# Will this change to a Trainium2 kernel pass its check?

The kernel runs 3 model parts in a row (bertb, ebf, cerebras) on the 8 cores of one Trainium2 chip. It is written with Tile and Bass and kept as a source tree under src/, which a build step joins into one file. The check builds it, runs it in the instruction-level simulator with the race detector on, and compares the outputs with a reference. The source before the change passes.

## The change

~~~diff
--- a/src/bertb/ffn.py
+++ b/src/bertb/ffn.py
@@ -96,20 +96,18 @@
             if h == 23 or (h % 6 == 5 and i == ORDER[1]):
                 op.then_inc(s.pe, 1)
     return n._replace(pe=n.pe + 29, act=n.act + 24)
-def norm_m(k, n):
+def norm_m(k, n, i, pe):
     nc, s, t = k.nc, k.s, k.t
+    m = TILES[i][1]
+    col = lambda c: t["stat"][0:m, 16 * i + c : 16 * i + c + 1]
+    ps, tmp = pair(k, 4 + 2 * i, m), t["tmp"][0:m, i, :]
     nc.vector.wait_ge(s.first["bcast"], 32)
-    for o, i in enumerate(ORDER):
-        m = TILES[i][1]
-        dve, pool = n.dve + 5 * o, n.pool + 2 * o
-        col = lambda c: t["stat"][0:m, 16 * i + c : 16 * i + c + 1]
-        ps, tmp = pair(k, 4 + 2 * i, m), t["tmp"][0:m, i, :]
-        nc.vector.wait_ge(s.pe, n.pe - 1 + o)
-        norm.stats(nc, s, dve, pool, ps, t["stat"], m, 16 * i, EPS, t["par"], shift=False)
-        nc.vector.wait_ge(s.dve, dve + 3)
-        nc.vector.scalar_tensor_tensor(halves(tmp), ps, col(norm.MEAN), halves(t["gm_bm"][0:m, 0, :]), ALU.subtract, ALU.mult).then_inc(s.dve, 1)
-        nc.vector.wait_ge(s.dve, dve + 4)
-        nc.vector.wait_ge(s.pool, pool + 2)
-        nc.vector.scalar_tensor_tensor(t["y0"][0:m, i, :], tmp, col(norm.RSTD), t["gm_bm"][0:m, 1, :], ALU.mult, ALU.add).then_inc(s.dve, 1)
-    return n._replace(dve=n.dve + 10, pool=n.pool + 4)
+    nc.vector.wait_ge(s.pe, pe)
+    norm.stats(nc, s, n.dve, n.pool, ps, t["stat"], m, 16 * i, EPS, t["par"], shift=False)
+    nc.vector.wait_ge(s.dve, n.dve + 3)
+    nc.vector.scalar_tensor_tensor(halves(tmp), ps, col(norm.MEAN), halves(t["gm_bm"][0:m, 0, :]), ALU.subtract, ALU.mult).then_inc(s.dve, 1)
+    nc.vector.wait_ge(s.dve, n.dve + 4)
+    nc.vector.wait_ge(s.pool, n.pool + 2)
+    nc.vector.scalar_tensor_tensor(t["y0"][0:m, i, :], tmp, col(norm.RSTD), t["gm_bm"][0:m, 1, :], ALU.mult, ALU.add).then_inc(s.dve, 1)
+    return n._replace(dve=n.dve + 5, pool=n.pool + 2)
 
--- a/src/ebf/attend.py
+++ b/src/ebf/attend.py
@@ -2,6 +2,7 @@
 from src.common import stream
 from src.common.mm import accumulate
 from src.common.types import ACT, ALU, AX
+from src.ebf import conv
 from src.ebf.config import HEAD, HEADS, LOC
 def rows_of(tensor, head):
     return tensor[64 * (head % 2) : 64 * (head % 2) + 64]
@@ -37,47 +38,69 @@
     ).then_inc(att["ex"], 1)
 def turn(k, n, h):
     nc, att, t = k.nc, k.s.att, k.t
+    copied = "rc" if h % 2 else "mx"
     nc.tensor.wait_ge(att["ex"], ATT["ex"] + h + 1)
     if h >= 2:
-        nc.tensor.wait_ge(att["mx"], ATT["mx"] + h - 1)
+        nc.tensor.wait_ge(att[copied], ATT[copied] + h // 2)
     for g in range(6):
         op = nc.tensor.transpose(k.arena.bank16(4 + h % 2, 128, 128, 128 * g), t["prob"][:, h % 2, 128 * g : 128 * g + 128], t["ident"][:])
     op.then_inc(att["st"], 1)
-    nc.vector.wait_ge(att["st"], ATT["st"] + h + 1)
+def copy(k, n, h):
+    engine = k.nc.scalar if h % 2 else k.nc.vector
+    att, t = k.s.att, k.t
+    engine.wait_ge(att["st"], ATT["st"] + h + 1)
     if h >= 2:
-        nc.vector.wait_ge(att["av"], ATT["av"] + h - 1)
-    nc.vector.tensor_copy(t["probT"][:, h % 2].rearrange("p g q -> p (g q)"), k.arena.bank16(4 + h % 2, 128, 768)).then_inc(att["mx"], 1)
+        engine.wait_ge(att["av"], ATT["av"] + h - 1)
+    dst, src = t["probT"][:, h % 2].rearrange("p g q -> p (g q)"), k.arena.bank16(4 + h % 2, 128, 768)
+    if h % 2:
+        k.nc.scalar.copy(dst, src).then_inc(att["rc"], 1)
+    else:
+        k.nc.vector.tensor_copy(dst, src).then_inc(att["mx"], 1)
 def product(k, n, h):
     nc, s, att, t = k.nc, k.s, k.s.att, k.t
     if h in (0, 6):
         nc.tensor.wait_ge(s.rx[f"val{h // 6}"], 16)
-    nc.tensor.wait_ge(att["mx"], ATT["mx"] + h + 1)
+    copied = "rc" if h % 2 else "mx"
+    nc.tensor.wait_ge(att[copied], ATT[copied] + h // 2 + 1)
     ps = k.arena.bank(6, 128, HEAD, HEAD * h)
     accumulate(nc, ps, [(t["probT"][:, h % 2, g, :], t["value_all"][:, g, HEAD * h : HEAD * h + HEAD]) for g in range(6)]).then_inc(att["av"], 1)
 def emit(k, n):
     nc, s, att, t = k.nc, k.s, k.s.att, k.t
-    nc.tensor.wait_ge(s.dve, n.dve)
     nc.tensor.wait_ge(s.act, n.act)
     nc.vector.memset(t["prob"][96:128], 0.0).then_inc(s.dve, 1)
     nc.scalar.wait_ge(s.dve, n.dve + 1)
+    nc.tensor.wait_ge(s.dve, n.dve + 1)
     score(k, n, 0)
     score(k, n, 1)
     exponential(k, n, 0)
     for h in range(HEADS):
         if h + 1 < HEADS:
             exponential(k, n, h + 1)
-        turn(k, n, h)
         if h + 2 < HEADS:
             score(k, n, h + 2)
+        if h == 1:
+            conv.taps(k, n.pe, n.dve + 1, 0, 7)
+        elif h == 3:
+            conv.taps(k, n.pe + 2, n.dve + 2, 1, 7)
+        elif h == 5:
+            conv.taps(k, n.pe + 3, n.dve + 3, 2, 7)
+        elif h == 7:
+            conv.project(k, n.pe + 4, n.dve + 4, 0, 7)
+        turn(k, n, h)
+        copy(k, n, h)
+        if h == 8:
+            nc.tensor.wait_ge(s.dve, n.dve + 7)
         if h:
             product(k, n, h - 1)
     product(k, n, HEADS - 1)
     sums = t["max_sum"][:, 12:24]
     nc.vector.wait_ge(att["ex"], ATT["ex"] + HEADS)
     nc.vector.reciprocal(sums, sums).then_inc(s.dve, 1)
-    nc.vector.wait_ge(s.dve, n.dve + 2)
+    nc.vector.wait_ge(s.dve, n.dve + 8)
     nc.vector.wait_ge(att["av"], ATT["av"] + HEADS)
     mix = k.arena.bank(6, LOC, 768).rearrange("p (h e) -> p h e", h=HEADS)
-    nc.vector.tensor_tensor(t["mixn"][0:LOC, :].rearrange("p (h e) -> p h e", h=HEADS), mix, sums.unsqueeze(2).broadcast_to([LOC, HEADS, HEAD]), ALU.mult).then_inc(s.dve, 1)
-    return n._replace(pe=n.pe + 2, dve=n.dve + 3)
+    each = sums.unsqueeze(2).broadcast_to([LOC, HEADS, HEAD])
+    nc.vector.tensor_tensor(t["mixn"][0:LOC, :].rearrange("p (h e) -> p h e", h=HEADS), mix, each, ALU.mult).then_inc(s.dve, 1)
+    conv.project(k, n.pe + 6, n.dve + 9, 1, 5)
+    return n._replace(pe=n.pe + 7, dve=n.dve + 12)
 
--- a/src/ebf/conv.py
+++ b/src/ebf/conv.py
@@ -1,46 +1,31 @@
 from src.common import stream
 from src.common.mm import accumulate, cols
-from src.common.types import ACT, ALU
+from src.common.types import ALU
 from src.common.vec import column
 from src.ebf.config import MID, NEAR, TAPS
-def taps(k, n):
+def taps(k, pe, dve, g, bank):
     nc, s, t = k.nc, k.s, k.t
-    nc.tensor.wait_ge(s.dve, n.dve)
-    nc.tensor.wait_ge(s.pool, n.pool)
-    nc.vector.wait_ge(s.act, n.act)
-    for g in range(3):
-        if g == 2:
-            nc.tensor.wait_ge(s.dve, n.dve + 1)
-        for c in range(4 * g, 4 * g + 4):
-            u = t["uT"][:, c, :].rearrange("p (g q) -> p g q", g=3)
-            ps = k.arena.bank(6 + g % 2, 128, MID, MID * (c % 4))
-            op = accumulate(nc, ps, [(t["dg7"][:, c, j, :], u[:, :, j : j + NEAR]) for j in range(TAPS)])
-        op.then_inc(s.pe, 1)
-        nc.vector.wait_ge(s.pe, n.pe + g + 1)
-        chunks = slice(4 * g, 4 * g + 4)
-        a = t["aT"][:, chunks, :].rearrange("p c (g q) -> p c g q", g=3)[:, :, :, 3:37]
-        conv = k.arena.bank(6 + g % 2, 128, 4 * MID).rearrange("p (c g q) -> p c g q", c=4, g=3)
-        nc.vector.tensor_tensor(t["gated"][:, chunks, :].rearrange("p c (g q) -> p c g q", g=3), a, conv, ALU.mult).then_inc(s.dve, 1)
-    return n._replace(pe=n.pe + 3, dve=n.dve + 3)
-def project(k, n):
+    nc.tensor.wait_ge(s.dve, dve)
+    for c in range(4 * g, 4 * g + 4):
+        u = t["uT"][:, c, :].rearrange("p (g q) -> p g q", g=3)
+        op = accumulate(nc, k.arena.bank(bank, 128, MID, MID * (c % 4)), [(t["dg7"][:, c, j, :], u[:, :, j : j + NEAR]) for j in range(TAPS)])
+    op.then_inc(s.pe, 1)
+    nc.vector.wait_ge(s.pe, pe + 1)
+    chunks = slice(4 * g, 4 * g + 4)
+    a = t["aT"][:, chunks, :].rearrange("p c (g q) -> p c g q", g=3)[:, :, :, 3:37]
+    conv = k.arena.bank(bank, 128, 4 * MID).rearrange("p (c g q) -> p c g q", c=4, g=3)
+    nc.vector.tensor_tensor(t["gated"][:, chunks, :].rearrange("p c (g q) -> p c g q", g=3), a, conv, ALU.mult).then_inc(s.dve, 1)
+def project(k, pe, dve, g, bank):
     nc, s, t = k.nc, k.s, k.t
     bias = cols(t["vec"], column("ebf_b_out"), 6)
+    nc.tensor.wait_ge(s.dve, dve)
     for b in range(2):
         stream.arrived(nc.tensor, s, k.u[f"ebf_out{b}"])
-    nc.tensor.wait_ge(s.dve, n.dve)
-    nc.tensor.wait_ge(s.act, n.act)
-    for m in range(6):
-        if m >= 4:
-            nc.tensor.wait_ge(s.act if m % 2 else s.dve, (n.act if m % 2 else n.dve) + m // 2 - 1)
-        ps = k.arena.bank(m % 4, 128, MID)
+    for m in range(3 * g, 3 * g + 3):
         w = lambda c: k.u[f"ebf_out{c // 6}"].tensor[:, c % 6, 128 * m : 128 * m + 128]
-        accumulate(nc, ps, [(w(c), t["gated"][:, c, :]) for c in range(12)]).then_inc(s.pe, 1)
-        dst = t["pairT"][:, 6 + m, :]
-        if m % 2:
-            nc.scalar.wait_ge(s.pe, n.pe + m + 1)
-            nc.scalar.activation(out=dst, in_=ps, func=ACT.Identity, bias=bias[m]).then_inc(s.act, 1)
-        else:
-            nc.vector.wait_ge(s.pe, n.pe + m + 1)
-            nc.vector.tensor_scalar(dst, ps, bias[m], None, ALU.add).then_inc(s.dve, 1)
-    return n._replace(pe=n.pe + 6, dve=n.dve + 3, act=n.act + 3)
+        op = accumulate(nc, k.arena.bank(bank, 128, MID, MID * (m % 3)), [(w(c), t["gated"][:, c, :]) for c in range(12)])
+    op.then_inc(s.pe, 1)
+    nc.vector.wait_ge(s.pe, pe + 1)
+    for m in range(3 * g, 3 * g + 3):
+        nc.vector.tensor_scalar(t["pairT"][:, 6 + m, :], k.arena.bank(bank, 128, MID, MID * (m % 3)), bias[m], None, ALU.add).then_inc(s.dve, 1)
 
--- a/src/ebf/gate.py
+++ b/src/ebf/gate.py
@@ -4,7 +4,7 @@
 from src.common.vec import column
 from src.ebf.config import CH, EPS, LOC
 ORDER = tuple(range(12, 24)) + tuple(range(12))
-SUM_AT = 18
+SUM_AT, VAR_AT = 13, 20
 def up(k, n):
     nc, s, t = k.nc, k.s, k.t
     bias = cols(t["vec"], column("ebf_b_in"), 24)
@@ -12,6 +12,8 @@
         if i == SUM_AT:
             sum_channels(k, n)
             center(k, n)
+        if i == VAR_AT:
+            variance(k, n)
         w = k.u[f"ebf_in{h // 6}"]
         if h % 6 == 0:
             stream.arrived(nc.tensor, s, w)
@@ -22,11 +24,12 @@
             nc.tensor.wait_ge(s.act, n.act)
         ps = k.arena.bank(i % 4, 128, LOC)
         accumulate(nc, ps, [(w.tensor[:, c, 128 * (h % 6) : 128 * (h % 6) + 128], t["hgT"][:, c, :]) for c in range(6)]).then_inc(s.pe, 1)
-        nc.scalar.wait_ge(s.pe, n.pe + i + 1 + (i >= SUM_AT))
+        nc.scalar.wait_ge(s.pe, n.pe + i + 1 + (i >= SUM_AT) + (i >= VAR_AT))
         dst = t["uT"][:, h - 12, :] if h >= 12 else t["aT"][:, h, :]
         nc.scalar.activation(out=dst, in_=ps, func=ACT.Gelu_apprx_tanh, bias=bias[h]).then_inc(s.act, 1)
-    scale(k, n)
-    return n._replace(pe=n.pe + 27, act=n.act + 24, dve=n.dve + 20, pool=n.pool + 1)
+    nc.tensor.wait_ge(s.dve, n.dve + 5)
+    accumulate(nc, k.arena.bank(4, 128, LOC), [(t["ones_f"][0:LOC, :], t["diag_g"][:])]).then_inc(s.pe, 1)
+    return n._replace(pe=n.pe + 27, act=n.act + 24, dve=n.dve + 5, pool=n.pool + 1)
 def sum_channels(k, n):
     k.nc.tensor.wait_ge(k.s.act, n.act + 12)
     ones = k.t["ones"][:, 0:128]
@@ -41,27 +44,31 @@
     nc.vector.tensor_tensor(t["cT"][:], t["uT"][:], everywhere(t["mean_g"][:]), ALU.subtract).then_inc(s.dve, 1)
     nc.vector.wait_ge(s.dve, n.dve + 2)
     nc.vector.tensor_tensor(t["sq"][:], t["cT"][:], t["cT"][:], ALU.mult).then_inc(s.dve, 1)
-def scale(k, n):
+def variance(k, n):
     nc, s, t = k.nc, k.s, k.t
     nc.tensor.wait_ge(s.dve, n.dve + 3)
     var = k.arena.bank(5, LOC, 1)
     accumulate(nc, var, [(t["sq"][:, c, :], t["ones"][:, 0:1]) for c in range(12)]).then_inc(s.pe, 1)
-    nc.vector.wait_ge(s.pe, n.pe + 26)
+    nc.vector.wait_ge(s.pe, n.pe + VAR_AT + 2)
     nc.vector.tensor_scalar(t["var_g"][:, 0:1], var, 1.0 / CH, EPS, ALU.mult, ALU.add).then_inc(s.dve, 1)
     nc.gpsimd.wait_ge(s.dve, n.dve + 4)
     nc.gpsimd.tensor_tensor(t["var_g"][:, 1:2], t["var_g"][:, 0:1], t["par"][0:LOC, 4:5], ALU.pow).then_inc(s.pool, 1)
     nc.vector.wait_ge(s.pool, n.pool + 1)
     nc.vector.tensor_scalar(t["diag_g"][:], t["ident"][0:LOC, 0:LOC], t["var_g"][:, 1:2], None, ALU.mult).then_inc(s.dve, 1)
-    nc.tensor.wait_ge(s.dve, n.dve + 5)
-    rstd = k.arena.bank(4, 128, LOC)
-    accumulate(nc, rstd, [(t["ones_f"][0:LOC, :], t["diag_g"][:])]).then_inc(s.pe, 1)
-    nc.vector.wait_ge(s.pe, n.pe + 27)
-    nc.vector.tensor_tensor(t["cT"][:], t["cT"][:], everywhere(rstd), ALU.mult).then_inc(s.dve, 1)
+def scale(k, n):
+    nc, s, t = k.nc, k.s, k.t
+    nc.vector.wait_ge(s.pe, n.pe)
+    nc.vector.tensor_tensor(t["cT"][:], t["cT"][:], everywhere(k.arena.bank(4, 128, LOC)), ALU.mult).then_inc(s.dve, 1)
     gain, bias = cols(t["vec"], column("ebf_g_s"), 12), cols(t["vec"], column("ebf_b_s"), 12)
-    nc.vector.wait_ge(s.dve, n.dve + 6)
-    for c in range(12):
+    nc.vector.wait_ge(s.dve, n.dve + 1)
+    nc.scalar.wait_ge(s.dve, n.dve + 1)
+    for c in range(7):
         nc.vector.tensor_scalar(t["uT"][:, c, :], t["cT"][:, c, :], gain[c], bias[c], ALU.mult, ALU.add).then_inc(s.dve, 1)
-    nc.vector.wait_ge(s.dve, n.dve + 18)
+    for c in range(7, 12):
+        nc.scalar.activation(out=t["uT"][:, c, :], in_=t["cT"][:, c, :], func=ACT.Identity, bias=bias[c], scale=gain[c]).then_inc(s.act, 1)
+    nc.vector.wait_ge(s.dve, n.dve + 8)
+    nc.vector.wait_ge(s.act, n.act + 5)
     for side, edge in ((2, slice(0, 4)), (3, slice(LOC - 4, LOC))):
         nc.vector.tensor_scalar(t["uT"][:, :, edge], t["uT"][:, :, edge], t["par"][:, side : side + 1], None, ALU.mult).then_inc(s.dve, 1)
+    return n._replace(dve=n.dve + 10, act=n.act + 5)
 
--- a/src/ebf/merge.py
+++ b/src/ebf/merge.py
@@ -8,7 +8,7 @@
     nc, s, t = k.nc, k.s, k.t
     w = k.u["ebf_o"]
     bias = cols(t["vec"], column("ebf_b_o"), 6)
-    nc.tensor.wait_ge(s.dve, n.dve)
+    nc.tensor.wait_ge(s.dve, n.dve - 3)
     for c in range(6):
         op = nc.tensor.transpose(k.arena.bank16(c // 3, 128, LOC, LOC * (c % 3)), t["mixn"][0:LOC, 128 * c : 128 * c + 128], t["ident"][0:LOC, 0:LOC])
         if c % 3 == 2:
--- a/src/ebf/norm_in.py
+++ b/src/ebf/norm_in.py
@@ -5,10 +5,10 @@
 def emit(k, n):
     nc, s, t = k.nc, k.s, k.t
     x = t["y0"][0:LOC, 1, :]
-    nc.vector.wait_ge(s.dve, n.dve - 5)
-    norm.stats(nc, s, n.dve, n.pool, halves(x), t["stat"], LOC, 0, EPS, t["par"])
+    nc.vector.wait_ge(s.dve, n.dve)
+    norm.stats(nc, s, n.dve, n.pool, halves(x), t["stat"], LOC, 16, EPS, t["par"])
     nc.scalar.wait_ge(s.pool, n.pool + 3)
-    norm.normalize(nc, s, t["xhat"][:], x, t["stat"], LOC, 0)
+    norm.normalize(nc, s, t["xhat"][:], x, t["stat"], LOC, 16)
     nc.tensor.wait_ge(s.act, n.act + 1)
     transpose.to_psum(nc, s, k.arena, t["xhat"], t["ident"], LOC, (0, 1))
     nc.vector.wait_ge(s.pe, n.pe + 1)
--- a/src/ebf/plan.py
+++ b/src/ebf/plan.py
@@ -7,12 +7,10 @@
 PE_NORM = before.PE_END
 PE_KEYS = PE_NORM + 2
 PE_VALUES = PE_KEYS + 6
-PE_QUERIES = PE_VALUES + 2
-PE_GATE = PE_QUERIES + 6
-PE_CONV = PE_GATE + 27
-PE_GATE_OUT = PE_CONV + 3
-PE_ATTEND = PE_GATE_OUT + 6
-PE_PROJECT = PE_ATTEND + 2
+PE_GATE = PE_VALUES + 2
+PE_QUERIES = PE_GATE + 27
+PE_ATTEND = PE_QUERIES + 6
+PE_PROJECT = PE_ATTEND + 7
 PE_MERGE = PE_PROJECT + 8
 PE_NORM_M = PE_MERGE + 4
 PE_UP = PE_NORM_M + 2
@@ -68,17 +66,17 @@
     rows = lambda name, r0, r1: ins[f"ebf_w_{name}"][r0:r1, :].rearrange("(k p) n -> p k n", p=128)
     out = [
         Unit("ebf_k", [128, 6, D], by_chunks(w("k", 0, D), 3), PE_VALUES),
-        Unit("ebf_v", [128, 6, D], by_chunks(w("v", 0, D), 3), PE_QUERIES),
-        Unit("ebf_q", [128, 6, D], by_chunks(w("q", 0, D), 3), PE_GATE),
+        Unit("ebf_v", [128, 6, D], by_chunks(w("v", 0, D), 3), PE_GATE),
     ]
-    for b, done in ((2, 6), (3, 12), (0, 18), (1, 25)):
+    for b, done in ((2, 6), (3, 12), (0, 19), (1, 26)):
         out.append(Unit(f"ebf_in{b}", [128, 6, D], by_chunks(w("in", D * b, D * b + D), 3), PE_GATE + done))
-    for b in range(2):
-        out.append(Unit(f"ebf_out{b}", [128, 6, D], by_chunks(rows("out", D * b, D * b + D), 3), PE_ATTEND))
+    out.append(Unit("ebf_q", [128, 6, D], by_chunks(w("q", 0, D), 3), PE_ATTEND))
     for b in range(2):
         window = lambda q: bass.AP(pbpad, pid * -32 + (736 - 256 * (2 - q) + 6 * b * PB), [[1, 40], [PB, 6], [1, D]])
         parts = [(slice(40 * q, 40 * q + 40), window(q)) for q in range(3)]
-        out.append(Unit(f"ebf_bias{b}", [LOC, 6, D], parts[0:2], PE_ATTEND + b + 1, parts[2]))
+        out.append(Unit(f"ebf_bias{b}", [LOC, 6, D], parts[0:2], PE_ATTEND + 2 + 4 * b, parts[2]))
+    for b in range(2):
+        out.append(Unit(f"ebf_out{b}", [128, 6, D], by_chunks(rows("out", D * b, D * b + D), 3), PE_PROJECT))
     out.append(Unit("ebf_o", [128, 6, D], by_chunks(w("o", 0, D), 3), PE_MERGE))
     for b in range(2):
         out.append(Unit(f"ebf_merge{b}", [128, 6, D], by_chunks(rows("merge", D * b, D * b + D), 3), PE_NORM_M))
--- a/src/ebf/project.py
+++ b/src/ebf/project.py
@@ -32,14 +32,14 @@
     nc.vector.tensor_copy(t["ha_own"][:].rearrange("p c (g q) -> p c g q", g=3), t["haT"][:].rearrange("p c (g q) -> p c g q", g=3)[:, :, :, 4:36]).then_inc(s.dve, 1)
     nc.tensor.wait_ge(s.dve, n.dve + 1)
     for b in range(2):
-        ps = pair(k.arena, 4, OWN)[:, b]
+        ps = pair(k.arena, 6, OWN)[:, b]
         part = slice(384 * b, 384 * b + 384)
         accumulate(nc, ps, [(t["ones"][0:1, 0:OWN], t["rows1"][0:1, B_V + 384 * b : B_V + 384 * b + 384])], stop=False)
         accumulate(nc, ps, [(t["ha_own"][:, c, :], w.tensor[:, c, part]) for c in range(6)], start=False).then_inc(s.pe, 1)
     nc.vector.wait_ge(s.pe, n.pe + 1)
-    nc.vector.tensor_copy(t["value_own"][:, 0:384], pair(k.arena, 4, OWN)[:, 0]).then_inc(s.dve, 1)
+    nc.vector.tensor_copy(t["value_own"][:, 0:384], pair(k.arena, 6, OWN)[:, 0]).then_inc(s.dve, 1)
     nc.scalar.wait_ge(s.pe, n.pe + 2)
-    nc.scalar.copy(t["value_own"][:, 384:], pair(k.arena, 4, OWN)[:, 1]).then_inc(s.act, 1)
+    nc.scalar.copy(t["value_own"][:, 384:], pair(k.arena, 6, OWN)[:, 1]).then_inc(s.act, 1)
     return n._replace(pe=n.pe + 2, dve=n.dve + 2, act=n.act + 1)
 def send(k, n):
     nc, s, t = k.nc, k.s, k.t
@@ -62,10 +62,10 @@
     bias = cols(t["vec"], column("ebf_b_q"), 6)
     for m in range(6):
         if m >= 2:
-            nc.tensor.wait_ge(s.dve, n.dve + m - 1)
+            nc.tensor.wait_ge(s.act, n.act + m - 1)
         ps = k.arena.bank(6 + m % 2, 128, LOC)
         accumulate(nc, ps, [(w.tensor[:, c, 128 * m : 128 * m + 128], t["haT"][:, c, :]) for c in range(6)]).then_inc(s.pe, 1)
-        nc.vector.wait_ge(s.pe, n.pe + m + 1)
-        nc.vector.tensor_scalar(t["qT"][:, m, :], ps, bias[m], 0.125, ALU.add, ALU.mult).then_inc(s.dve, 1)
-    return n._replace(pe=n.pe + 6, dve=n.dve + 6)
+        nc.scalar.wait_ge(s.pe, n.pe + m + 1)
+        nc.scalar.activation(out=t["qT"][:, m, :], in_=ps, func=ACT.Identity, bias=bias[m], scale=0.125).then_inc(s.act, 1)
+    return n._replace(pe=n.pe + 6, act=n.act + 6)
 
--- a/src/ebf/taps.py
+++ b/src/ebf/taps.py
@@ -4,8 +4,10 @@
 def gate(k, n):
     k.nc.gpsimd.wait_ge(k.s.dve, n.dve)
     k.nc.gpsimd.wait_ge(k.s.pool, n.pool)
+    b_q = k.t["vec"][:, column("ebf_b_q") : column("ebf_b_q") + 6]
+    k.nc.gpsimd.tensor_scalar(b_q, b_q, 0.125, None, ALU.mult).then_inc(k.s.pool, 1)
     diagonals(k, "dg7", column("ebf_taps"), 7)
-    return n._replace(pool=n.pool + 12)
+    return n._replace(pool=n.pool + 13)
 def merge(k, n):
     mid = k.t["vec"][:, column("ebf_merge_taps") + 12 : column("ebf_merge_taps") + 24]
     k.nc.gpsimd.tensor_scalar(mid, mid, 1.0, None, ALU.add).then_inc(k.s.pool, 1)
--- a/src/schedule.py
+++ b/src/schedule.py
@@ -13,7 +13,7 @@
 from src.common.kernel import Kernel
 from src.common.types import BF16, Counts
 from src.ebf import attend as ebf_attend
-from src.ebf import conv, gate, hand, merge, mlp, norm_in, taps
+from src.ebf import gate, hand, merge, mlp, norm_in, taps
 from src.ebf import load as ebf_load
 from src.ebf import output as ebf_output
 from src.ebf import plan as ebf_plan
@@ -63,28 +63,27 @@
     n = ffn.project(k, n)
     nc.sync.wait_ge(s.pe, n.pe)
     ebf_load.rows(k)
-    stream.load(nc, s, [u for u in k.u.values() if bertb_plan.PE_OUT < u.after <= ebf_plan.PE_CONV])
+    stream.load(nc, s, [u for u in k.u.values() if bertb_plan.PE_OUT < u.after <= ebf_plan.PE_ATTEND])
     n = ffn.norm_a(k, n)
     before_up = n
     ffn.up(k, n)
     n = ffn.down(k, before_up)
-    n = ffn.norm_m(k, n)
-    n = taps.select(k, n)
-    return n
+    n = ffn.norm_m(k, n, 1, bertb_plan.PE_END - 1)
+    return taps.select(k, n)
 def ebf(k, n, pid):
     n = norm_in.emit(k, n)
     n = ebf_project.keys(k, n)
     n = ebf_project.values(k, n)
     ebf_project.send(k, n)
+    n = ffn.norm_m(k, n, 0, bertb_plan.PE_END)
     output.send(k, n)
+    n = gate.up(k, n)
+    n = gate.scale(k, n)
     n = ebf_project.queries(k, n)
-    n = gate.up(k, n)
-    n = conv.taps(k, n)
+    n = ebf_attend.emit(k, n)
     k.nc.sync.wait_ge(k.s.dve, n.dve)
     cer_load.rows(k, pid)
-    stream.load(k.nc, k.s, [u for u in k.u.values() if u.after > ebf_plan.PE_CONV])
-    n = conv.project(k, n)
-    n = ebf_attend.emit(k, n)
+    stream.load(k.nc, k.s, [u for u in k.u.values() if u.after > ebf_plan.PE_ATTEND])
     n = merge.project(k, n)
     n = merge.emit(k, n)
     n = mlp.norm_m(k, n)
~~~

## Review

The diff renumbers the PE_ counts in src/ebf/plan.py, moves queries behind gate, and gives ebf_q, ebf_bias and ebf_out new release counts and order. Which tiles, memory placements and weight units does this file fix, and which counts guard each unit?

~~~text
$ cat -n src/ebf/plan.py | sed -n '1,80p'
1	from concourse import bass
2	from src.bertb import plan as before
3	from src.common import arena as A
4	from src.common.stream import Unit, by_chunks
5	from src.common.types import BF16, F32
6	from src.ebf.config import D, LOC, MID, OWN
7	PE_NORM = before.PE_END
8	PE_KEYS = PE_NORM + 2
9	PE_VALUES = PE_KEYS + 6
10	PE_QUERIES = PE_VALUES + 2
11	PE_GATE = PE_QUERIES + 6
12	PE_CONV = PE_GATE + 27
13	PE_GATE_OUT = PE_CONV + 3
14	PE_ATTEND = PE_GATE_OUT + 6
15	PE_PROJECT = PE_ATTEND + 2
16	PE_MERGE = PE_PROJECT + 8
17	PE_NORM_M = PE_MERGE + 4
18	PE_UP = PE_NORM_M + 2
19	PE_DOWN = PE_UP + 12
20	PE_HAND = PE_DOWN + 1
21	PE_END = PE_HAND + 1
22	B_V, B_MERGE, B_DOWN = 0, 768, 1536
23	PB = 1552
24	def tensors(arena):
25	    diagonals = A.table(arena, A.DIAG, A.WORK, [("dg7", [128, 12, 7, 128], BF16, 0), ("dg3", [128, 12, 3, 128], BF16, 21504)])
26	    return diagonals | A.table(
27	        arena, A.WORK, A.END,
28	        [
29	            ("rows1", [1, 2304], BF16, 0),
30	            ("mixn", [128, D], BF16, 4608),
31	            ("mixT1", [128, 6, LOC], BF16, 6144),
32	            ("aT", [128, 12, LOC], BF16, 9632),
33	            ("uT", [128, 12, LOC], BF16, 12512),
34	            ("cT", [128, 12, LOC], BF16, 15392),
35	            ("sq", [128, 12, LOC], BF16, 18272),
36	            ("mean_g", [128, LOC], F32, 21152),
37	            ("var_g", [LOC, 2], F32, 21632),
38	            ("diag_g", [LOC, LOC], F32, 27840),
39	            ("gated", [128, 12, MID], BF16, 22112),
40	            ("pairT", [128, 12, MID], BF16, 24576),
41	            ("mT", [128, 12, OWN], BF16, 15392),
42	            ("ones_f", [128, 128], F32, 27328),
43	            ("prob", [128, 2, D], BF16, 29344),
44	            ("probT", [128, 2, 6, 128], BF16, 32416),
45	            ("key_all", [128, 8, 6, OWN], BF16, 35648),
46	            ("value_all", [128, 6, D], BF16, 44864),
47	            ("xhat", [LOC, D], BF16, 54080),
48	            ("haT", [128, 6, LOC], BF16, 55616),
49	            ("hgT", [128, 6, LOC], BF16, 57056),
50	            ("key_own", [128, 6, OWN], BF16, 58496),
51	            ("value_own", [OWN, D], BF16, 59648),
52	            ("qT", [128, 6, LOC], BF16, 61184),
53	            ("x2", [OWN, D], BF16, 62720),
54	            ("xhat2", [OWN, D], BF16, 64256),
55	            ("h2T", [128, 6, OWN], BF16, 65792),
56	            ("hid1T", [128, 12, OWN], BF16, 66944),
57	            ("y1", [OWN, D], BF16, 61184),
58	            ("hand_all", [128, 8, 6, 32], BF16, 69248),
59	            ("max_sum", [LOC, 24], F32, 27232),
60	            ("sel", [LOC, OWN], BF16, 27040),
61	            ("ha_own", [128, 6, OWN], BF16, 66944),
62	            ("xhat3", [32, D], BF16, 54080),
63	            ("hand_own", [128, 6, 32], BF16, 58496),
64	        ],
65	    )
66	def units(ins, pbpad, pid):
67	    w = lambda name, c0, c1: ins[f"ebf_w_{name}"][:, c0:c1].rearrange("(k p) n -> p k n", p=128)
68	    rows = lambda name, r0, r1: ins[f"ebf_w_{name}"][r0:r1, :].rearrange("(k p) n -> p k n", p=128)
69	    out = [
70	        Unit("ebf_k", [128, 6, D], by_chunks(w("k", 0, D), 3), PE_VALUES),
71	        Unit("ebf_v", [128, 6, D], by_chunks(w("v", 0, D), 3), PE_QUERIES),
72	        Unit("ebf_q", [128, 6, D], by_chunks(w("q", 0, D), 3), PE_GATE),
73	    ]
74	    for b, done in ((2, 6), (3, 12), (0, 18), (1, 25)):
75	        out.append(Unit(f"ebf_in{b}", [128, 6, D], by_chunks(w("in", D * b, D * b + D), 3), PE_GATE + done))
76	    for b in range(2):
77	        out.append(Unit(f"ebf_out{b}", [128, 6, D], by_chunks(rows("out", D * b, D * b + D), 3), PE_ATTEND))
78	    for b in range(2):
79	        window = lambda q: bass.AP(pbpad, pid * -32 + (736 - 256 * (2 - q) + 6 * b * PB), [[1, 40], [PB, 6], [1, D]])
80	        parts = [(slice(40 * q, 40 * q + 40), window(q)) for q in range(3)]
~~~

Lines 26-65 place ebf tiles in the WORK area as byte offsets (key_all at 35648, value_all at 44864, xhat at 54080); lines 70-77 free each unit at a PE count. The file imports bertb's plan at line 2. The diff delays norm_m of tile 0 past ebf's values, so where do tmp, gm_bm, y0 and PE_END of bertb lie?

~~~text
$ cat -n src/bertb/plan.py | sed -n '1,75p'
1	from concourse import bass
2	from src.bertb.config import D, HALF, LOC, T
3	from src.common import arena as A
4	from src.common.stream import Unit, by_chunks
5	from src.common.types import BF16, F32
6	PAD = T + 8
7	def tensors(arena):
8	    first = [
9	        ("xs", [128, 10, D], BF16, 0),
10	        ("xT", [128, 6, PAD], BF16, 15360),
11	        ("wkqv", [128, 3, 6, 192], BF16, 30816),
12	        ("ka", [128, T], BF16, 42336),
13	        ("kb", [128, T], BF16, 44896),
14	        ("qa", [128, T], BF16, 47456),
15	        ("qbn", [64, PAD], BF16, 50016),
16	        ("qb", [128, 8 * HALF], BF16, 52608),
17	        ("vab", [128, 10, 2, 128], BF16, 54080),
18	        ("recv", [128, 8, LOC], BF16, 59200),
19	        ("rows0", [1, 2112], BF16, 62144),
20	        ("own", [120, 2, D], BF16, 67136),
21	        ("gm_bm", [120, 2, D], BF16, 70208),
22	        ("pm", [128, 8], F32, 73280),
23	        ("nm", [128, 16], BF16, 73312),
24	        ("y0", [120, 2, D], BF16, 73568),
25	    ]
26	    over_xs = [
27	        ("pt", [128, 4, 512], BF16, 0),
28	        ("mixa", [64, PAD], BF16, 4096),
29	        ("send", [128, 8, LOC], BF16, 6688),
30	        ("rinv", [64, 512], F32, 9632),
31	        ("kept", [64, 2, 480], F32, 11680),
32	    ]
33	    ffn = [
34	        ("zhat", [120, 2, D], BF16, 15360),
35	        ("x1T", [128, 6, LOC], BF16, 18432),
36	        ("hidT", [128, 24, LOC], BF16, 20640),
37	        ("tmp", [120, 2, D], F32, 29472),
38	    ]
39	    return A.table(arena, A.WORK, A.END, first + over_xs + ffn)
40	PE_PROJECT, PE_VEC, PE_ATTEND, PE_OUT, PE_NORM, PE_UP, PE_DOWN, PE_END = 0, 16, 19, 22, 24, 28, 52, 57
41	ATT = {"sc": 32, "mx": 32, "nm": 16, "rw": 16, "rc": 5, "st": 50, "ex": 50, "av": 50, "mv": 5}
42	B_KQV, B_O, B_DOWN = 0, 576, 1344
43	def units(ins):
44	    wo, up, down = ins["bertb_w_o"], ins["bertb_w_up"], ins["bertb_w_down"]
45	    lo, hi = slice(0, 64), slice(64, 128)
46	    out = []
47	    for h in range(2):
48	        a = bass.AP(wo, 128 * h * D, [[D, 64], [192 * D, 4], [1, D]])
49	        b = bass.AP(wo, 64 * D, [[D, 64], [192 * D, 4], [1, D]])
50	        out.append(Unit(f"bertb_wo{h}", [128, 4, D], [(lo, a), (hi, b)], PE_NORM))
51	    for b in range(4):
52	        src = up[:, 768 * b : 768 * b + 768].rearrange("(k p) n -> p k n", p=128)
53	        out.append(Unit(f"bertb_up{b}", [128, 6, 768], by_chunks(src, 3), PE_UP + 6 * b + 6))
54	    for b in range(4):
55	        src = down[768 * b : 768 * b + 768, :].rearrange("(k p) n -> p k n", p=128)
56	        out.append(Unit(f"bertb_down{b}", [128, 6, D], by_chunks(src, 3), PE_DOWN + b + 1 + b // 3))
57	    return out
~~~

gm_bm lies at 70208-73280 and hand_all at 69248-72320, so they share 70208-72320; tmp ends at 35616, below key_all at 35648. Hazards: hand_all's writer against the late gm_bm reads, banks 4-5, and stat. The diff runs send before norm_m of tile 0: what do keys, values, send and queries wait for, and which banks do they use?

~~~text
$ cat -n src/ebf/project.py | sed -n '1,72p'
1	from src.common import exchange, stream
2	from src.common.mm import accumulate, cols, pair
3	from src.common.types import ACT, ALU
4	from src.common.vec import column
5	from src.ebf.config import D, LOC, OWN, own
6	from src.ebf.plan import B_V
7	def keys(k, n):
8	    nc, s, t = k.nc, k.s, k.t
9	    w = k.u["ebf_k"]
10	    stream.arrived(nc.tensor, s, w)
11	    nc.tensor.wait_ge(s.dve, n.dve - 3)
12	    nc.tensor.wait_ge(s.act, n.act - 3)
13	    bias = cols(t["vec"], column("ebf_b_k"), 6)
14	    for m in range(6):
15	        if m >= 2:
16	            nc.tensor.wait_ge(s.act if m % 2 else s.dve, (n.act if m % 2 else n.dve) + m // 2)
17	        ps = k.arena.bank(2 + m % 2, 128, LOC)
18	        accumulate(nc, ps, [(w.tensor[:, c, 128 * m : 128 * m + 128], t["haT"][:, c, :]) for c in range(6)]).then_inc(s.pe, 1)
19	        dst = t["key_own"][:, m, :].rearrange("p (g q) -> p g q", g=3)
20	        if m % 2:
21	            nc.scalar.wait_ge(s.pe, n.pe + m + 1)
22	            nc.scalar.activation(out=dst, in_=own(ps), func=ACT.Identity, bias=bias[m]).then_inc(s.act, 1)
23	        else:
24	            nc.vector.wait_ge(s.pe, n.pe + m + 1)
25	            nc.vector.tensor_scalar(dst, own(ps), bias[m], None, ALU.add).then_inc(s.dve, 1)
26	    return n._replace(pe=n.pe + 6, dve=n.dve + 3, act=n.act + 3)
27	def values(k, n):
28	    nc, s, t = k.nc, k.s, k.t
29	    w = k.u["ebf_v"]
30	    stream.arrived(nc.tensor, s, w)
31	    nc.tensor.wait_ge(s.first["row1"], 48)
32	    nc.vector.tensor_copy(t["ha_own"][:].rearrange("p c (g q) -> p c g q", g=3), t["haT"][:].rearrange("p c (g q) -> p c g q", g=3)[:, :, :, 4:36]).then_inc(s.dve, 1)
33	    nc.tensor.wait_ge(s.dve, n.dve + 1)
34	    for b in range(2):
35	        ps = pair(k.arena, 4, OWN)[:, b]
36	        part = slice(384 * b, 384 * b + 384)
37	        accumulate(nc, ps, [(t["ones"][0:1, 0:OWN], t["rows1"][0:1, B_V + 384 * b : B_V + 384 * b + 384])], stop=False)
38	        accumulate(nc, ps, [(t["ha_own"][:, c, :], w.tensor[:, c, part]) for c in range(6)], start=False).then_inc(s.pe, 1)
39	    nc.vector.wait_ge(s.pe, n.pe + 1)
40	    nc.vector.tensor_copy(t["value_own"][:, 0:384], pair(k.arena, 4, OWN)[:, 0]).then_inc(s.dve, 1)
41	    nc.scalar.wait_ge(s.pe, n.pe + 2)
42	    nc.scalar.copy(t["value_own"][:, 384:], pair(k.arena, 4, OWN)[:, 1]).then_inc(s.act, 1)
43	    return n._replace(pe=n.pe + 2, dve=n.dve + 2, act=n.act + 1)
44	def send(k, n):
45	    nc, s, t = k.nc, k.s, k.t
46	    nc.gpsimd.wait_ge(s.tx, 16)
47	    for i in range(2):
48	        nc.gpsimd.wait_ge(s.dve, n.dve - 3 + i)
49	        nc.gpsimd.wait_ge(s.act, n.act - 3 + 2 * i)
50	        part = slice(3 * i, 3 * i + 3)
51	        to, mine = t["key_all"][:, :, part].rearrange("p r m q -> p r (m q)"), t["key_own"][:, part].rearrange("p m q -> p (m q)")
52	        exchange.gather(k, to, mine, f"key{i}", "R p f -> S p R f")
53	    nc.gpsimd.wait_ge(s.dve, n.dve)
54	    nc.gpsimd.wait_ge(s.act, n.act)
55	    for i in range(2):
56	        part = slice(384 * i, 384 * i + 384)
57	        exchange.gather(k, t["value_all"][:, :, part], t["value_own"][:, part], f"val{i}", "R (g i) f -> S (R i) g f", g=6)
58	def queries(k, n):
59	    nc, s, t = k.nc, k.s, k.t
60	    w = k.u["ebf_q"]
61	    stream.arrived(nc.tensor, s, w)
62	    bias = cols(t["vec"], column("ebf_b_q"), 6)
63	    for m in range(6):
64	        if m >= 2:
65	            nc.tensor.wait_ge(s.dve, n.dve + m - 1)
66	        ps = k.arena.bank(6 + m % 2, 128, LOC)
67	        accumulate(nc, ps, [(w.tensor[:, c, 128 * m : 128 * m + 128], t["haT"][:, c, :]) for c in range(6)]).then_inc(s.pe, 1)
68	        nc.vector.wait_ge(s.pe, n.pe + m + 1)
69	        nc.vector.tensor_scalar(t["qT"][:, m, :], ps, bias[m], 0.125, ALU.add, ALU.mult).then_inc(s.dve, 1)
70	    return n._replace(pe=n.pe + 6, dve=n.dve + 6)
~~~

keys uses banks 2-3, values moves to 6-7, and send (lines 44-57) waits on s.tx, s.dve and s.act before exchange.gather, with no count covering the later norm_m of tile 0. So gm_bm against a peer's hand_all write is an open hazard. Who writes, reads or places hand_all, gm_bm and y0, and where is gather called?

~~~text
$ grep -rnE 'hand_all|gm_bm|"y0"|gather\(|ebf_hand|hand\.(emit|send)|first\["bcast"\]' src
src/ebf/norm_in.py:7:    x = t["y0"][0:LOC, 1, :]
src/ebf/hand.py:10:    exchange.gather(k, k.dram["y1_all"][:, :], x, "seg2", "R p f -> S (R p) f")
src/ebf/hand.py:23:    exchange.gather(k, t["hand_all"][:].rearrange("p r c q -> p r (c q)"), t["hand_own"][:].rearrange("p c q -> p (c q)"), "hand", "R p f -> S p R f")
src/ebf/project.py:52:        exchange.gather(k, to, mine, f"key{i}", "R p f -> S p R f")
src/ebf/project.py:57:        exchange.gather(k, t["value_all"][:, :, part], t["value_own"][:, part], f"val{i}", "R (g i) f -> S (R i) g f", g=6)
src/ebf/merge.py:48:        accumulate(nc, ps, [(t["sel"][:], t["y0"][0:LOC, 1, part])], stop=False)
src/ebf/plan.py:58:            ("hand_all", [128, 8, 6, 32], BF16, 69248),
src/schedule.py:26:        shapes = {"y0": [1280, 768], "y1": [768, 768], "y2": [256, 1536], "y1_all": [256, 768], "xpad": [264, 768], "pbpad": [12, ebf_plan.PB]}
src/schedule.py:94:    n = hand.emit(k, n)
src/common/exchange.py:6:def gather(k, out, in_, sem, pattern, **sizes):
src/cerebras/project.py:13:        src = t["hand_all"][:, :, c % 6, :]
src/cerebras/attend.py:37:    exchange.gather(k, t["mix_all"][:], t["mix_own"][:], "mix2", "R p f -> S p R f")
src/cerebras/out.py:24:    exchange.gather(k, t["stat_all"][:].rearrange("p r i c -> p r (i c)"), t["stat_own"][:].rearrange("p i c -> p (i c)"), "stat2", "R p f -> S p R f")
src/cerebras/out.py:26:    exchange.gather(k, t["row_all"][:].rearrange("p r i c -> p r (i c)"), t["row_own"][:].rearrange("p i c -> p (i c)"), "row2", "R p f -> S p R f")
src/bertb/output.py:5:    y0, out = k.t["y0"], k.dram["y0"]
src/bertb/plan.py:21:        ("gm_bm", [120, 2, D], BF16, 70208),
src/bertb/plan.py:24:        ("y0", [120, 2, D], BF16, 73568),
src/bertb/ffn.py:101:    nc.vector.wait_ge(s.first["bcast"], 32)
src/bertb/ffn.py:110:        nc.vector.scalar_tensor_tensor(halves(tmp), ps, col(norm.MEAN), halves(t["gm_bm"][0:m, 0, :]), ALU.subtract, ALU.mult).then_inc(s.dve, 1)
src/bertb/ffn.py:113:        nc.vector.scalar_tensor_tensor(t["y0"][0:m, i, :], tmp, col(norm.RSTD), t["gm_bm"][0:m, 1, :], ALU.mult, ALU.add).then_inc(s.dve, 1)
src/bertb/load.py:21:        nc.sync.dma_start(out=k.t["gm_bm"][:, i, :], in_=bass.AP(k.ins[name], 0, [[0, 120], [1, D]])).then_inc(s.first["bcast"], 16)
~~~

hand_all is gathered into at src/ebf/hand.py:23, after a first gather with semaphore seg2 at line 10; gm_bm's readers are norm_m lines 110 and 113. Does hand.py make a core wait for all peers (seg2) before the hand gather?

~~~text
$ cat -n src/ebf/hand.py | sed -n '1,30p'
1	from src.common import exchange, norm
2	from src.common.mm import halves
3	from src.ebf.config import EPS
4	def emit(k, n):
5	    nc, s, t = k.nc, k.s, k.t
6	    m, x = 32, t["y1"][0:32, :]
7	    nc.gpsimd.wait_ge(s.tx, 80)
8	    nc.gpsimd.wait_ge(s.dve, n.dve)
9	    nc.gpsimd.wait_ge(s.act, n.act)
10	    exchange.gather(k, k.dram["y1_all"][:, :], x, "seg2", "R p f -> S (R p) f")
11	    nc.vector.wait_ge(s.dve, n.dve)
12	    nc.vector.wait_ge(s.act, n.act)
13	    norm.stats(nc, s, n.dve, n.pool, halves(x), t["stat"], m, 0, EPS, t["par"])
14	    nc.scalar.wait_ge(s.pool, n.pool + 3)
15	    norm.normalize(nc, s, t["xhat3"][:], x, t["stat"], m, 0)
16	    nc.tensor.wait_ge(s.act, n.act + 1)
17	    for c in range(6):
18	        op = nc.tensor.transpose(k.arena.bank16(0, 128, m, m * c), t["xhat3"][:, 128 * c : 128 * c + 128], t["ident"][0:m, 0:m])
19	    op.then_inc(s.pe, 1)
20	    nc.vector.wait_ge(s.pe, n.pe + 1)
21	    nc.vector.tensor_copy(t["hand_own"][:].rearrange("p c q -> p (c q)"), k.arena.bank16(0, 128, 6 * m)).then_inc(s.dve, 1)
22	    nc.gpsimd.wait_ge(s.dve, n.dve + 4)
23	    exchange.gather(k, t["hand_all"][:].rearrange("p r c q -> p r (c q)"), t["hand_own"][:].rearrange("p c q -> p (c q)"), "hand", "R p f -> S p R f")
24	    return n._replace(dve=n.dve + 4, pool=n.pool + 3, act=n.act + 1, pe=n.pe + 1)
~~~

exchange.gather, defined at src/common/exchange.py:6 and used by the key, value, seg2 and hand transfers, decides who writes a peer's memory. Does gather itself wait for every peer, and which semaphore does it raise on whom?

~~~text
$ cat -n src/common/exchange.py | sed -n '1,40p'
1	from concourse import replica_groups as groups
2	N_CORE = 8
3	ARRIVED = 16
4	def scatter(k, out, in_, sem, pattern):
5	    k.nc.gpsimd.remote_dma_broadcast_einops(out, in_, remote_sem=k.s.rx[sem], local_sem=k.s.tx, rearrange=pattern)
6	def gather(k, out, in_, sem, pattern, **sizes):
7	    k.nc.gpsimd.remote_dma_broadcast_einops(out, in_, remote_sem=k.s.rx[sem], local_sem=k.s.tx, repeat=pattern, sizes=sizes or None)
8	def arms(k):
9	    for arm in k.nc.gpsimd.switch_core_id(n=128):
10	        rank = arm.logical % N_CORE
11	        phys = groups.logical_to_physical_core_id(arm.logical - rank)
12	        to = type(arm.pa).from_phys(phys)
13	        mask = groups.get_dma_mask_from_physical(arm.pa.phys, phys)
14	        def send(out, in_, sem):
15	            k.nc.gpsimd.remote_dma(
16	                out_ap=out, in_ap=in_, remote_sem=k.s.rx[sem], local_sem=k.s.sent, pid=to.pnc, routing_id=to.rid, dma_engine_mask=mask
17	            )
18	        yield rank, send
19	def collect(k, sem, count):
20	    for arm in k.nc.gpsimd.switch_core_id(n=128):
21	        if arm.logical % N_CORE == 0:
22	            k.nc.gpsimd.wait_ge(k.s.rx[sem], count * sum(engines(r) for r in range(N_CORE)))
23	    k.nc.gpsimd.nop().then_inc(k.s.done, 1)
24	def leave(k, broadcasts, sends):
25	    for arm in k.nc.gpsimd.switch_core_id(n=128):
26	        k.nc.gpsimd.wait_ge(k.s.sent, engines(arm.logical % N_CORE) * sends)
27	    k.nc.gpsimd.wait_ge(k.s.tx, ARRIVED * broadcasts)
28	def engines(rank):
29	    return 16 if rank < 4 else 8
~~~

Before hand, lines 7-9 and 22 wait on the core's own s.tx, s.dve and s.act; gather raises rx on peers and tx at home, and shows no wait for peers. No order for gm_bm appears there. Which other remote sends and rx waits, in bertb/output.py or elsewhere, could carry a core's norm_m of tile 0 to a peer before its hand gather?

~~~text
$ grep -rnE '\.rx\b|s\.tx|s\.sent|s\.done|scatter\(|collect\(|arms\(|leave\(|output\.send|barrier|send\(' src
src/ebf/output.py:3:def send(k, n):
src/ebf/output.py:6:    for rank, to_rank0 in exchange.arms(k):
src/ebf/hand.py:7:    nc.gpsimd.wait_ge(s.tx, 80)
src/ebf/project.py:44:def send(k, n):
src/ebf/project.py:46:    nc.gpsimd.wait_ge(s.tx, 16)
src/ebf/attend.py:22:        nc.tensor.wait_ge(s.rx[f"key{h // 6}"], 16)
src/ebf/attend.py:53:        nc.tensor.wait_ge(s.rx[f"val{h // 6}"], 16)
src/schedule.py:31:        done = {(k.s.done, i + 1): [dram[f"y{i}"][:]] for i in range(3)}
src/schedule.py:32:        done[k.s.done, 3] += [x[:] for x in (*t.values(), *(u.tensor for u in units.values()), arena.psum)]
src/schedule.py:33:        done[k.s.done, 3] += [dram[x][:] for x in ("y1_all", "xpad", "pbpad")]
src/schedule.py:61:    exchange.scatter(k, t["recv"][:], t["send"][:].rearrange("p r q -> p (r q)"), "mix0", "R p (S f) -> S p R f")
src/schedule.py:78:    ebf_project.send(k, n)
src/schedule.py:79:    output.send(k, n)
src/schedule.py:95:    ebf_output.send(k, n)
src/schedule.py:96:    exchange.collect(k, "out0", output.SENDS)
src/schedule.py:106:    exchange.collect(k, "out1", ebf_output.SENDS)
src/schedule.py:110:    cer_output.send(k, n)
src/schedule.py:111:    exchange.leave(k, 11, output.SENDS + ebf_output.SENDS + cer_output.SENDS)
src/schedule.py:112:    exchange.collect(k, "out2", cer_output.SENDS)
src/common/exchange.py:4:def scatter(k, out, in_, sem, pattern):
src/common/exchange.py:5:    k.nc.gpsimd.remote_dma_broadcast_einops(out, in_, remote_sem=k.s.rx[sem], local_sem=k.s.tx, rearrange=pattern)
src/common/exchange.py:7:    k.nc.gpsimd.remote_dma_broadcast_einops(out, in_, remote_sem=k.s.rx[sem], local_sem=k.s.tx, repeat=pattern, sizes=sizes or None)
src/common/exchange.py:8:def arms(k):
src/common/exchange.py:14:        def send(out, in_, sem):
src/common/exchange.py:16:                out_ap=out, in_ap=in_, remote_sem=k.s.rx[sem], local_sem=k.s.sent, pid=to.pnc, routing_id=to.rid, dma_engine_mask=mask
src/common/exchange.py:19:def collect(k, sem, count):
src/common/exchange.py:22:            k.nc.gpsimd.wait_ge(k.s.rx[sem], count * sum(engines(r) for r in range(N_CORE)))
src/common/exchange.py:23:    k.nc.gpsimd.nop().then_inc(k.s.done, 1)
src/common/exchange.py:24:def leave(k, broadcasts, sends):
src/common/exchange.py:26:        k.nc.gpsimd.wait_ge(k.s.sent, engines(arm.logical % N_CORE) * sends)
src/common/exchange.py:27:    k.nc.gpsimd.wait_ge(k.s.tx, ARRIVED * broadcasts)
src/cerebras/output.py:4:def send(k, n):
src/cerebras/output.py:7:    for rank, to_rank0 in exchange.arms(k):
src/cerebras/mlp.py:11:    nc.vector.wait_ge(s.rx["stat2"], 16)
src/cerebras/mlp.py:16:    nc.vector.wait_ge(s.rx["row2"], 16)
src/cerebras/mlp.py:75:    exchange.scatter(k, t["sum_all"][:].rearrange("p r (i c) -> p r i c", i=2), t["part"][:], "sum2", "R p i (S c) -> S p R i c")
src/cerebras/mlp.py:85:    nc.tensor.wait_ge(s.rx["sum2"], 16)
src/cerebras/project.py:10:    nc.vector.wait_ge(s.rx["hand"], 16)
src/cerebras/project.py:11:    nc.scalar.wait_ge(s.rx["hand"], 16)
src/cerebras/load.py:32:    k.nc.sync.wait_ge(k.s.rx["seg2"], 16)
(44 lines in all)
~~~

In the 40 of 44 lines printed, output.send (schedule.py:79) is a remote send that follows norm_m of tile 0, but its out0 is collected only at line 96, behind hand.emit at line 94; the key and val waits in attend.py belong to gathers that the diff issues ahead of norm_m of tile 0. The diff also issues stream.load for units after PE_ATTEND only behind attend.emit and a sync wait, while ebf_bias and ebf_out are given counts above PE_ATTEND. Stream is imported from src/common: what does after mean, and on which queues does load issue the units?

~~~text
$ cat -n src/common/stream.py | sed -n '1,70p'
1	from typing import NamedTuple
2	from src.common.arena import BASE, N_SLOT, SLOT
3	from src.common.sems import N_LOAD
4	from src.common.types import BF16
5	class Unit(NamedTuple):
6	    name: str
7	    shape: list
8	    halves: list
9	    done: int
10	    third: tuple = ()
11	def by_chunks(source, k):
12	    rows = slice(None)
13	    return [((rows, slice(0, k)), source[:, 0:k]), ((rows, slice(k, None)), source[:, k:])]
14	class Placed(NamedTuple):
15	    name: str
16	    tensor: object
17	    number: int
18	    halves: list
19	    after: int
20	    third: tuple
21	def place(arena, units):
22	    out = {}
23	    for u, unit in enumerate(units):
24	        assert len(unit.halves) == 2, unit.name
25	        t = arena.place(unit.name, unit.shape, BF16, BASE + u % N_SLOT * SLOT)
26	        out[unit.name] = Placed(unit.name, t, u, unit.halves, units[u - N_SLOT].done if u >= N_SLOT else 0, unit.third)
27	    return out
28	def load(nc, s, units):
29	    for p in units:
30	        if p.after:
31	            nc.sync.wait_ge(s.pe, p.after)
32	        if p.number >= N_LOAD:
33	            nc.sync.wait_ge(s.load[p.number % N_LOAD], 32 * (p.number // N_LOAD))
34	        for index, source in p.halves:
35	            nc.sync.dma_start(out=p.tensor[index], in_=source).then_inc(s.load[p.number % N_LOAD], 16)
36	        if p.third:
37	            nc.sync.dma_start(out=p.tensor[p.third[0]], in_=p.third[1]).then_inc(s.first[p.name], 16)
38	def arrived(engine, s, p):
39	    engine.wait_ge(s.load[p.number % N_LOAD], 32 * (p.number // N_LOAD + 1))
40	    if p.third:
41	        engine.wait_ge(s.first[p.name], 16)
~~~

Placed.after is the done count of the unit N_SLOT places earlier, so bias and out units need not fall behind the late sync wait; N_SLOT remains unprinted. The diff now splits probT copies into att mx and att rc, six each, instead of twelve mx. Which bases of ATT do the ebf and later attention stages use, and who else counts mx and rc?

~~~text
$ grep -rnE 'ATT\b|att\[|N_SLOT|N_LOAD =|EBF_ATT|norm_m\(|taps\.(gate|merge|select)' src
src/ebf/mlp.py:7:def norm_m(k, n):
src/ebf/attend.py:1:from src.bertb.plan import ATT
src/ebf/attend.py:14:        nc.tensor.wait_ge(att["ex"], ATT["ex"] + h - 1)
src/ebf/attend.py:26:    op.then_inc(att["sc"], 1)
src/ebf/attend.py:27:    nc.vector.wait_ge(att["sc"], ATT["sc"] + h + 1)
src/ebf/attend.py:28:    nc.vector.tensor_reduce(t["max_sum"][:, h : h + 1], ps, AX.X, ALU.max, negate=True).then_inc(att["nm"], 1)
src/ebf/attend.py:31:    nc.scalar.wait_ge(att["nm"], ATT["nm"] + h + 1)
src/ebf/attend.py:33:        nc.scalar.wait_ge(att["st"], ATT["st"] + h - 1)
src/ebf/attend.py:37:    ).then_inc(att["ex"], 1)
src/ebf/attend.py:40:    nc.tensor.wait_ge(att["ex"], ATT["ex"] + h + 1)
src/ebf/attend.py:42:        nc.tensor.wait_ge(att["mx"], ATT["mx"] + h - 1)
src/ebf/attend.py:45:    op.then_inc(att["st"], 1)
src/ebf/attend.py:46:    nc.vector.wait_ge(att["st"], ATT["st"] + h + 1)
src/ebf/attend.py:48:        nc.vector.wait_ge(att["av"], ATT["av"] + h - 1)
src/ebf/attend.py:49:    nc.vector.tensor_copy(t["probT"][:, h % 2].rearrange("p g q -> p (g q)"), k.arena.bank16(4 + h % 2, 128, 768)).then_inc(att["mx"], 1)
src/ebf/attend.py:54:    nc.tensor.wait_ge(att["mx"], ATT["mx"] + h + 1)
src/ebf/attend.py:56:    accumulate(nc, ps, [(t["probT"][:, h % 2, g, :], t["value_all"][:, g, HEAD * h : HEAD * h + HEAD]) for g in range(6)]).then_inc(att["av"], 1)
src/ebf/attend.py:76:    nc.vector.wait_ge(att["ex"], ATT["ex"] + HEADS)
src/ebf/attend.py:79:    nc.vector.wait_ge(att["av"], ATT["av"] + HEADS)
src/schedule.py:56:    n = taps.gate(k, n)
src/schedule.py:59:    nc.gpsimd.wait_ge(s.att["mv"], len(attend.CHUNKS))
src/schedule.py:62:    n = taps.merge(k, n)
src/schedule.py:71:    n = ffn.norm_m(k, n)
src/schedule.py:72:    n = taps.select(k, n)
src/schedule.py:90:    n = mlp.norm_m(k, n)
src/schedule.py:105:    n = cer_mlp.norm_m(k, n)
src/common/arena.py:4:N_SLOT = 11
src/common/arena.py:5:CONST = BASE + N_SLOT * SLOT
src/common/stream.py:2:from src.common.arena import BASE, N_SLOT, SLOT
src/common/stream.py:25:        t = arena.place(unit.name, unit.shape, BF16, BASE + u % N_SLOT * SLOT)
src/common/stream.py:26:        out[unit.name] = Placed(unit.name, t, u, unit.halves, units[u - N_SLOT].done if u >= N_SLOT else 0, unit.third)
src/common/sems.py:2:N_LOAD = 8
src/common/sems.py:15:ATT = ("sc", "mx", "nm", "rw", "rc", "st", "ex", "av", "mv")
src/common/sems.py:27:        att={k: new(f"att_{k}") for k in ATT},
src/cerebras/mlp.py:7:def norm_m(k, n):
src/bertb/plan.py:41:ATT = {"sc": 32, "mx": 32, "nm": 16, "rw": 16, "rc": 5, "st": 50, "ex": 50, "av": 50, "mv": 5}
src/bertb/ffn.py:16:    nc.tensor.wait_ge(s.att["mx"], 2 * 16)
src/bertb/ffn.py:99:def norm_m(k, n):
src/bertb/attend.py:22:        nc.tensor.wait_ge(att["mx"], j - 1)
src/bertb/attend.py:26:    op.then_inc(att["sc"], 1)
(63 lines in all)
~~~

N_SLOT is 11, so the loads of ebf_bias and ebf_out wait for the counts of the units eleven earlier, and ATT bases were not used by files beyond bertb and ebf in the printed part (40 of 63 lines). What does the simulator's race detector record for accesses by a peer core's remote DMA?

~~~text
$ grep -rnE '(race|vector_clock|happens.before).*(remote|core|peer|cross|detect)|(remote|cross.core).*race' lib/concourse
(library or docs, not printed)
~~~

The results pointed to lib/concourse/sliced_timeline_sim.py lines 51-60, which refuse race detection with a slice_ns other than 1, as a longer slice can make a delivery from another machine late; deliveries between cores are likely checked too, but the rule itself was not shown. Do the pages in docs say whether a write into a peer's SBUF counts as a race with the peer's own reads?

~~~text
$ grep -rnE '[Rr]ace.*(remote|core|peer|deliver|order|clock)|(remote|other core|peer).*(order|race|overwrite|ready)' docs
(library or docs, not printed)
~~~

docs/trainium-docs/memories/02-psum.md:206 says that the simulator's race detector raises PsumBankConflict when accesses of two engines to the same bank and quadrant are unordered. The diff has norm_m read banks 4-5 late, and sum_channels follows. What orders gate's PE writes to banks 4 and 5 after that read?

~~~text
$ cat -n src/ebf/gate.py | sed -n '1,67p'
1	from src.common import stream
2	from src.common.mm import accumulate, cols
3	from src.common.types import ACT, ALU
4	from src.common.vec import column
5	from src.ebf.config import CH, EPS, LOC
6	ORDER = tuple(range(12, 24)) + tuple(range(12))
7	SUM_AT = 18
8	def up(k, n):
9	    nc, s, t = k.nc, k.s, k.t
10	    bias = cols(t["vec"], column("ebf_b_in"), 24)
11	    for i, h in enumerate(ORDER):
12	        if i == SUM_AT:
13	            sum_channels(k, n)
14	            center(k, n)
15	        w = k.u[f"ebf_in{h // 6}"]
16	        if h % 6 == 0:
17	            stream.arrived(nc.tensor, s, w)
18	        if i >= 4:
19	            nc.tensor.wait_ge(s.act, n.act + i - 3)
20	        else:
21	            nc.tensor.wait_ge(s.dve, n.dve)
22	            nc.tensor.wait_ge(s.act, n.act)
23	        ps = k.arena.bank(i % 4, 128, LOC)
24	        accumulate(nc, ps, [(w.tensor[:, c, 128 * (h % 6) : 128 * (h % 6) + 128], t["hgT"][:, c, :]) for c in range(6)]).then_inc(s.pe, 1)
25	        nc.scalar.wait_ge(s.pe, n.pe + i + 1 + (i >= SUM_AT))
26	        dst = t["uT"][:, h - 12, :] if h >= 12 else t["aT"][:, h, :]
27	        nc.scalar.activation(out=dst, in_=ps, func=ACT.Gelu_apprx_tanh, bias=bias[h]).then_inc(s.act, 1)
28	    scale(k, n)
29	    return n._replace(pe=n.pe + 27, act=n.act + 24, dve=n.dve + 20, pool=n.pool + 1)
30	def sum_channels(k, n):
31	    k.nc.tensor.wait_ge(k.s.act, n.act + 12)
32	    ones = k.t["ones"][:, 0:128]
33	    accumulate(k.nc, k.arena.bank(4, 128, LOC), [(ones, k.t["uT"][:, c, :]) for c in range(12)]).then_inc(k.s.pe, 1)
34	def everywhere(stat):
35	    return stat.unsqueeze(1).broadcast_to([128, 12, LOC])
36	def center(k, n):
37	    nc, s, t = k.nc, k.s, k.t
38	    nc.vector.wait_ge(s.pe, n.pe + SUM_AT + 1)
39	    nc.vector.tensor_scalar(t["mean_g"][:], k.arena.bank(4, 128, LOC), 1.0 / CH, None, ALU.mult).then_inc(s.dve, 1)
40	    nc.vector.wait_ge(s.dve, n.dve + 1)
41	    nc.vector.tensor_tensor(t["cT"][:], t["uT"][:], everywhere(t["mean_g"][:]), ALU.subtract).then_inc(s.dve, 1)
42	    nc.vector.wait_ge(s.dve, n.dve + 2)
43	    nc.vector.tensor_tensor(t["sq"][:], t["cT"][:], t["cT"][:], ALU.mult).then_inc(s.dve, 1)
44	def scale(k, n):
45	    nc, s, t = k.nc, k.s, k.t
46	    nc.tensor.wait_ge(s.dve, n.dve + 3)
47	    var = k.arena.bank(5, LOC, 1)
48	    accumulate(nc, var, [(t["sq"][:, c, :], t["ones"][:, 0:1]) for c in range(12)]).then_inc(s.pe, 1)
49	    nc.vector.wait_ge(s.pe, n.pe + 26)
50	    nc.vector.tensor_scalar(t["var_g"][:, 0:1], var, 1.0 / CH, EPS, ALU.mult, ALU.add).then_inc(s.dve, 1)
51	    nc.gpsimd.wait_ge(s.dve, n.dve + 4)
52	    nc.gpsimd.tensor_tensor(t["var_g"][:, 1:2], t["var_g"][:, 0:1], t["par"][0:LOC, 4:5], ALU.pow).then_inc(s.pool, 1)
53	    nc.vector.wait_ge(s.pool, n.pool + 1)
54	    nc.vector.tensor_scalar(t["diag_g"][:], t["ident"][0:LOC, 0:LOC], t["var_g"][:, 1:2], None, ALU.mult).then_inc(s.dve, 1)
55	    nc.tensor.wait_ge(s.dve, n.dve + 5)
56	    rstd = k.arena.bank(4, 128, LOC)
57	    accumulate(nc, rstd, [(t["ones_f"][0:LOC, :], t["diag_g"][:])]).then_inc(s.pe, 1)
58	    nc.vector.wait_ge(s.pe, n.pe + 27)
59	    nc.vector.tensor_tensor(t["cT"][:], t["cT"][:], everywhere(rstd), ALU.mult).then_inc(s.dve, 1)
60	    gain, bias = cols(t["vec"], column("ebf_g_s"), 12), cols(t["vec"], column("ebf_b_s"), 12)
61	    nc.vector.wait_ge(s.dve, n.dve + 6)
62	    for c in range(12):
63	        nc.vector.tensor_scalar(t["uT"][:, c, :], t["cT"][:, c, :], gain[c], bias[c], ALU.mult, ALU.add).then_inc(s.dve, 1)
64	    nc.vector.wait_ge(s.dve, n.dve + 18)
65	    for side, edge in ((2, slice(0, 4)), (3, slice(LOC - 4, LOC))):
66	        nc.vector.tensor_scalar(t["uT"][:, :, edge], t["uT"][:, :, edge], t["par"][:, side : side + 1], None, ALU.mult).then_inc(s.dve, 1)
~~~

gate.py lines 20-22 make PE wait for n.dve before each of its first four accumulations, and n then includes norm_m of tile 0, so banks 4 and 5 are ordered. Still open is gm_bm against a peer's hand_all write; the detector's rule for peer writes was not read. Does the check report that pair as a race?

## Verdict

1. The change: norm_m of tile 0 runs after ebf_project.send; before, both tiles' norm_m ran ahead of keys, values and send.
2. Banks 4-5: values moves to banks 6-7; gate.py:20-22 waits for n.dve, which includes norm_m of tile 0, before sum_channels writes bank 4. Closed. tmp ends at 29472 + 6144 = 35616, below key_all at 35648. Closed.
3. Weight loads: stream.py:26 sets after from the unit N_SLOT = 11 earlier (arena.py:4). The late load therefore does not hold bias and out units by their own done counts; a deadlock is unlikely.
4. Attention counts: six mx and six rc increments match the waits in the diff. The truncated grep leaves later users of mx and rc unseen, hence open but light.
5. Main risk: gm_bm is 70208-73280 (bertb/plan.py:22-24 puts pm next at 73280, then nm, then y0 at 73568), hand_all is 69248 + 3072 = 72320, so 70208-72320 is shared. norm_m reads gm_bm on DVE.
6. Before, those reads preceded the key and value gathers, which attend.py:22 and 53 await on peers ahead of hand.py:23. Now they follow send, whose waits (project.py:46-54) do not include them. hand.py:7-9 and 22 wait for the core's own tx, dve and act; line 10's seg2 is not awaited there. A peer's hand write is thus unordered with this core's gm_bm reads.
7. The detector's treatment of peer writes is likely to count this: data race.

Forecast: data race.

## The check

~~~text
tile_stack_bertb_ebf_cerebras.py: 41 modules, 1874 lines
E   concourse.bass_interp.WorkerRaceCondition: Worker process crashed during simulation: 2 (exit code 1), 3 (exit code 1), 4 (exit code 1), 6 (exit code 1), 7 (exit code 1), 8 (exit code 1)
E   Worker 2 raised bass_rust.RaceCondition: Multi-core race on timed_kernel/hand_all_160: prior op issued by core 1, current op issued by core 6 (detected on core 1)
E   WRITE(timed_kernel/hand_all_160) without proper synchronization with prior op READ(timed_kernel/gm_bm_116) which is core 1 DVE instruction #129, but this WRITE is only synchronized with core 1 DVE instructions through #125.
E   Prior Instruction I-1992 : DVE TensorScalarPtr wait:S[dve]>=72 out=[dt.float32@timed_kernel/tmp_128_set:[[1536, 64], [1, 768]]] in=[dt.float32@psum_set+2048:[[4096, 64], [512, 2], [1, 384]], dt.float32@timed_kernel/stat_103_set+12:[[32, 64], [1, 1]], dt.bfloat16@timed_kernel/gm_bm_116_set:[[1536, 64], [1, 768]]] op0=AluOpType.subtract reverse0=False op1=AluOpType.mult reverse1=False apply_transpose=False is_tensor_scalar_addr=False is_scalar_tensor_tensor=True is_tensor_tensor_scan=False negate_second_output=False  update:S[dve]++1 layer=timed_kernel
E   Current Instruction I-3918 :  PL RemoteDMABroadcastHostgenTriggerAnt wait:S[dve]>=120 out=[dt.bfloat16@timed_kernel/hand_all_160_set:[[1536, 128], [1, 1536]]] in=[dt.bfloat16@timed_kernel/hand_own_165_set:[[192, 128], [1, 192]]] contiguous_bytes=384 remote_sem=149 remote_sem_name=rx_hand local_sem_update=SyncUpdate(sync_type='semaphore', id=158, ant_name='tx', update_mode='sem-add-imm', update_value=16, update_reg=None) src_stride_d=0 src_stride_i=262144 src_stride_j=0 dst_stride_s=384 dst_stride_i=262144 dst_stride_j=0 dim_i=128 dim_j=1 dst_shared=False cce=0 cce_dtype=0 replica_group_size=8 port_peer_only=False  layer=timed_kernel
E   Prior READ AP: PhysicalAccessPattern(ap=[[1536, 64], [1, 768]], offset=0, dtype=dt.bfloat16, dynamic_ap_info=None, memref='timed_kernel/gm_bm_116', memsetref='timed_kernel/gm_bm_116_set', shape_register=None, bass_ap=None)
E   Current WRITE AP: PhysicalAccessPattern(ap=[[1536, 128], [1, 192]], offset=1152, dtype=dt.bfloat16, dynamic_ap_info=None, memref='timed_kernel/hand_all_160', memsetref='timed_kernel/hand_all_160_set', shape_register=None, bass_ap=None)
E   Shadow view of prior READ:1180
E   Shadow view of current WRITE:2187
E   Prior Instruction Traceback:
E     File "test_sim_stack_bertb_ebf_cerebras.py", line 1161, in test_tile_stack_bertb_ebf_cerebras
E       _rtest()
E     File "test_sim_stack_bertb_ebf_cerebras.py", line 867, in test_tile_stack_bertb_ebf_cerebras
E       _ret = tile_stack_bertb_ebf_cerebras_kernel(tc, ins, outs)
E     File "src/main.py:15, in tile_stack_bertb_ebf_cerebras_kernel
E       schedule__run(tc, ins, outs)
E     File "src/schedule.py:36, in schedule__run
E       n = schedule__ebf(k, n, pid)
E     File "src/schedule.py:78, in schedule__ebf
E       n = bertb_ffn__norm_m(k, n, 0, bertb_plan__PE_END)
E     File "src/bertb/ffn.py:108, in bertb_ffn__norm_m
E       nc.vector.scalar_tensor_tensor(bertb_ffn__halves(tmp), ps, col(common_norm__MEAN), bertb_ffn__halves(t["gm_bm"][0:m, 0, :]), common_types__ALU.subtract, common_types__ALU.mult).then_inc(s.dve, 1)
E   Current Instruction Traceback:
E     File "test_sim_stack_bertb_ebf_cerebras.py", line 1161, in test_tile_stack_bertb_ebf_cerebras
E       _rtest()
E     File "test_sim_stack_bertb_ebf_cerebras.py", line 867, in test_tile_stack_bertb_ebf_cerebras
E       _ret = tile_stack_bertb_ebf_cerebras_kernel(tc, ins, outs)
E     File "src/main.py:15, in tile_stack_bertb_ebf_cerebras_kernel
E       schedule__run(tc, ins, outs)
E     File "src/schedule.py:36, in schedule__run
E       n = schedule__ebf(k, n, pid)
E     File "src/schedule.py:93, in schedule__ebf
E       n = ebf_hand__emit(k, n)
E     File "src/ebf/hand.py:23, in ebf_hand__emit
E       common_exchange__gather(k, t["hand_all"][:].rearrange("p r c q -> p r (c q)"), t["hand_own"][:].rearrange("p c q -> p (c q)"), "hand", "R p f -> S p R f")
E     File "src/common/exchange.py:7, in common_exchange__gather
E       k.nc.gpsimd.remote_dma_broadcast_einops(out, in_, remote_sem=k.s.rx[sem], local_sem=k.s.tx, repeat=pattern, sizes=sizes or None)
E     File "concourse/bass.py", line 830, in remote_dma_broadcast_einops
E   (The other workers' errors are in this exception's `raised`, and on stderr.)
1 failed
~~~

## Finding the cause

The run reports a race: DVE's read of gm_bm at ffn.py:108 on core 1 against core 6's hand_all write at hand.py:23, synchronized only through DVE instruction 125, not 129. Do the other crashed workers in check.log name the same pair of tensors, or another one that needs a cure too?

~~~text
$ grep -rnE 'Multi-core race|without proper synchronization|raised bass_rust' check.log
31:bass_rust.RaceCondition: Multi-core race on timed_kernel/hand_all_160: prior op issued by core 6, current op issued by core 3 (detected on core 6)
93:bass_rust.RaceCondition: Multi-core race on timed_kernel/hand_all_160: prior op issued by core 1, current op issued by core 6 (detected on core 1)
155:bass_rust.RaceCondition: Multi-core race on timed_kernel/hand_all_160: prior op issued by core 3, current op issued by core 6 (detected on core 3)
217:bass_rust.RaceCondition: Multi-core race on timed_kernel/hand_all_160: prior op issued by core 5, current op issued by core 6 (detected on core 5)
279:bass_rust.RaceCondition: Multi-core race on timed_kernel/hand_all_160: prior op issued by core 7, current op issued by core 6 (detected on core 7)
341:bass_rust.RaceCondition: Multi-core race on timed_kernel/hand_all_160: prior op issued by core 2, current op issued by core 6 (detected on core 2)
402:E   Worker 2 raised bass_rust.RaceCondition: Multi-core race on timed_kernel/hand_all_160: prior op issued by core 1, current op issued by core 6 (detected on core 1)
403:E   WRITE(timed_kernel/hand_all_160) without proper synchronization with prior op READ(timed_kernel/gm_bm_116) which is core 1 DVE instruction #129, but this WRITE is only synchronized with core 1 DVE instructions through #125.
~~~

Every printed Multi-core race line names hand_all; among the printed lines, gm_bm and DVE #129 stand only in line 403, for core 1. One cure moves the last value gather behind norm_m of tile 0; another moves the tile. bertb's plan places its tiles between A.WORK and A.END: how much room does arena.py leave between the last tile y0 at 73568 and END?

~~~text
$ cat -n src/common/arena.py | sed -n '1,45p'
1	from src.common.types import BF16, F32, U8
2	BASE = 16512
3	SLOT = 9216
4	N_SLOT = 11
5	CONST = BASE + N_SLOT * SLOT
6	CONST_BYTES = 4096
7	DIAG = CONST + CONST_BYTES
8	DIAG_BYTES = 30720
9	WORK = DIAG + DIAG_BYTES
10	END = 229344
11	BANK = 512
12	class Arena:
13	    def __init__(self, nc, stack):
14	        self.nc = nc
15	        stack.enter_context(nc.sbuf_tensor("slab", [128, END - BASE], U8))
16	        self.psum = nc.alloc_psum_tensor("psum", [128, 8 * BANK], F32)
17	        self.psum16 = self.psum[:].bitcast(BF16)
18	    def place(self, name, shape, dtype, offset):
19	        assert BASE <= offset and offset % 32 == 0, (name, offset)
20	        return self.nc.alloc_sbuf_tensor_at(name, shape, dtype, offset=offset)
21	    def bank(self, b, rows, cols, lo=0, row0=0):
22	        return self.psum[row0 : row0 + rows, b * BANK + lo : b * BANK + lo + cols]
23	    def bank16(self, b, rows, cols, lo=0):
24	        return self.psum16[0:rows, 2 * b * BANK + lo : 2 * b * BANK + lo + cols]
25	def table(arena, base, limit, rows):
26	    out = {}
27	    for name, shape, dtype, offset in rows:
28	        size = 4 if dtype == F32 else 2
29	        for n in shape[1:]:
30	            size *= n
31	        assert base + offset + size <= limit, (name, base + offset + size, limit)
32	        out[name] = arena.place(name, shape, dtype, base + offset)
33	    return out
~~~

output.send follows norm_m of tile 0 in the changed schedule and issues from gpsimd. Moving the last value gather between the two would put a wait for norm_m's DVE work on that queue. Does output.send already make gpsimd wait for s.dve at that point, so that the gather would add no new stall?

~~~text
$ cat -n src/bertb/output.py | sed -n '1,25p'
1	from src.common import exchange
2	SENDS = 4
3	def send(k, n):
4	    k.nc.gpsimd.wait_ge(k.s.dve, n.dve)
5	    y0, out = k.t["y0"], k.dram["y0"]
6	    for rank, to_rank0 in exchange.arms(k):
7	        to_rank0(out[64 * rank : 64 * rank + 64, :], y0[0:64, 0, :], "out0")
8	        for g in range(3):
9	            row = 512 + 256 * g + 32 * rank
10	            to_rank0(out[row : row + 32, :], y0[40 * g + 4 : 40 * g + 36, 1, :], "out0")
~~~

The race is set off by the order of send and norm_m in the changed schedule. The lines from the ffn stage to the hand stage decide where a split gather would stand. What does the changed schedule put between values, send, norm_m and output.send?

~~~text
$ cat -n src/schedule.py | sed -n '50,100p'
50	    ebf_load.position_bias(k)
51	    stream.load(nc, s, [u for u in k.u.values() if u.after <= bertb_plan.PE_OUT])
52	    n = project.frames(k, n)
53	    n = project.emit(k, n)
54	    n = project.half_of_b(k, n)
55	    n = vec.transpose(nc, s, n, k.arena, t["vec_rows"], t["ident"], t["vec"], 0)
56	    n = taps.gate(k, n)
57	    n = attend.emit(k, n)
58	    n = attend.windows_of_a(k, n)
59	    nc.gpsimd.wait_ge(s.att["mv"], len(attend.CHUNKS))
60	    nc.gpsimd.wait_ge(s.pool, n.pool)
61	    exchange.scatter(k, t["recv"][:], t["send"][:].rearrange("p r q -> p (r q)"), "mix0", "R p (S f) -> S p R f")
62	    n = taps.merge(k, n)
63	    n = ffn.project(k, n)
64	    nc.sync.wait_ge(s.pe, n.pe)
65	    ebf_load.rows(k)
66	    stream.load(nc, s, [u for u in k.u.values() if bertb_plan.PE_OUT < u.after <= ebf_plan.PE_ATTEND])
67	    n = ffn.norm_a(k, n)
68	    before_up = n
69	    ffn.up(k, n)
70	    n = ffn.down(k, before_up)
71	    n = ffn.norm_m(k, n, 1, bertb_plan.PE_END - 1)
72	    return taps.select(k, n)
73	def ebf(k, n, pid):
74	    n = norm_in.emit(k, n)
75	    n = ebf_project.keys(k, n)
76	    n = ebf_project.values(k, n)
77	    ebf_project.send(k, n)
78	    n = ffn.norm_m(k, n, 0, bertb_plan.PE_END)
79	    output.send(k, n)
80	    n = gate.up(k, n)
81	    n = gate.scale(k, n)
82	    n = ebf_project.queries(k, n)
83	    n = ebf_attend.emit(k, n)
84	    k.nc.sync.wait_ge(k.s.dve, n.dve)
85	    cer_load.rows(k, pid)
86	    stream.load(k.nc, k.s, [u for u in k.u.values() if u.after > ebf_plan.PE_ATTEND])
87	    n = merge.project(k, n)
88	    n = merge.emit(k, n)
89	    n = mlp.norm_m(k, n)
90	    before_up = n
91	    mlp.up(k, n)
92	    n = mlp.down(k, before_up)
93	    n = hand.emit(k, n)
94	    ebf_output.send(k, n)
95	    exchange.collect(k, "out0", output.SENDS)
96	    return n
97	def cerebras(k, n, pid):
98	    n = cer_load.masks(k, n)
99	    cer_load.residual(k, pid)
100	    n = cer_project.gains(k, n)
~~~

arena.py:2-10 gives WORK at 16512 + 11 * 9216 + 4096 + 30720 = 152704; END - WORK is 76640, where y0 (73568 + 3072) ends, so no room is left behind it. output.py:4 already makes gpsimd wait for n.dve after norm_m. Does the check pass with the second value gather behind that wait?

The message names core 1's DVE read of gm_bm (ffn.py:108, instruction 129) and core 6's hand_all write (hand.py:23), synchronized through DVE instruction 125. gm_bm covers 70208-73280 and hand_all 69248-72320, so the two share bytes. In the changed schedule.py, line 77 sends keys and values before line 78 runs norm_m of tile 0. A peer waits for those keys and values in its attention before its hand gather, so its write is ordered after DVE work that preceded the send, and not after the norm_m reads. The move of norm_m of tile 0 behind ebf_project.send set it off. Holding back the gather val1 until s.dve reaches the count after norm_m restores the order; keys and val0 still leave early.

~~~diff
--- a/src/ebf/project.py
+++ b/src/ebf/project.py
@@ -52,9 +52,10 @@
         exchange.gather(k, to, mine, f"key{i}", "R p f -> S p R f")
     nc.gpsimd.wait_ge(s.dve, n.dve)
     nc.gpsimd.wait_ge(s.act, n.act)
-    for i in range(2):
-        part = slice(384 * i, 384 * i + 384)
-        exchange.gather(k, t["value_all"][:, :, part], t["value_own"][:, part], f"val{i}", "R (g i) f -> S (R i) g f", g=6)
+    send_values(k, 0)
+def send_values(k, i):
+    t, part = k.t, slice(384 * i, 384 * i + 384)
+    exchange.gather(k, t["value_all"][:, :, part], t["value_own"][:, part], f"val{i}", "R (g i) f -> S (R i) g f", g=6)
 def queries(k, n):
     nc, s, t = k.nc, k.s, k.t
     w = k.u["ebf_q"]
--- a/src/schedule.py
+++ b/src/schedule.py
@@ -76,6 +76,8 @@
     n = ebf_project.values(k, n)
     ebf_project.send(k, n)
     n = ffn.norm_m(k, n, 0, bertb_plan.PE_END)
+    k.nc.gpsimd.wait_ge(k.s.dve, n.dve)
+    ebf_project.send_values(k, 1)
     output.send(k, n)
     n = gate.up(k, n)
     n = gate.scale(k, n)
~~~

The check likely passes. Each peer's product of head 6 waits for val1, which now follows gpsimd's wait for the DVE count after norm_m of tile 0, so hand_all writes come after the gm_bm reads. The number of gathers, hence every tx count, is unchanged. A further race later in the run remains possible.

~~~text
tile_stack_bertb_ebf_cerebras.py: 41 modules, 1877 lines
Relative error of output 0 in the simulator: 3.541e-03
Relative error of output 1 in the simulator: 5.658e-03
Relative error of output 2 in the simulator: 6.309e-03
1 passed
~~~

The fix was run again with one part left out at a time (lines of the changed kernel):
- src/ebf/project.py:55: needed; without it: 
- src/schedule.py:79: needed; without it: E   concourse.bass_interp.DeadlockException: Deadlock detected!

## Why

hand_all (69248-72320, src/ebf/plan.py) and gm_bm (70208-73280, src/bertb/plan.py) share bytes of the WORK area. The change put norm_m of tile 0 behind ebf_project.send in src/schedule.py, so the key and value gathers no longer waited for its gm_bm reads. A peer awaits these gathers in its attention before its hand gather (hand.py:23), which thus was not ordered after those reads. The check raised RaceCondition: core 1's gm_bm read was DVE instruction 129, core 6's hand_all write was synchronized through 125 only.

With a gpsimd wait for norm_m's s.dve count, then the val1 gather, the check passed. No run left out the wait alone, so the runs do not isolate it.

Peers' hand_all writes raced when no key or value gather waited for norm_m of tile 0, and held when at least val1 did.

Read before the verdict: src/ebf/plan.py:1-80, src/bertb/plan.py:1-75, src/ebf/project.py:1-72, src/ebf/hand.py:1-30, src/common/exchange.py:1-40, src/common/stream.py:1-70, src/ebf/gate.py:1-67.
